# Will this change to a Trainium2 kernel pass its check?

The kernel runs 3 model parts in a row (glmedge, zamba, falcon3) on the 8 cores of one Trainium2 chip. It is written with Tile and Bass and kept as a source tree under src/, which a build step joins into one file. The check builds it, runs it in the instruction-level simulator with the race detector on, and compares the outputs with a reference. The source before the change passes.

## The change

~~~diff
--- a/src/common/consts.py
+++ b/src/common/consts.py
@@ -1,18 +1,17 @@
 from src.common.types import BF16, F32, OP
 PLAN = [
-    ("ident", "const", 0, [128, 128], BF16), ("identf", "const", 256, [128, 128], F32), ("tri", "const", 768, [128, 128], F32),
-    ("onesf", "const", 1280, [128, 128], F32), ("ones", "const", 1792, [128, 128], BF16), ("mask", "const", 2048, [128, 128], BF16),
+    ("ident", "const", 0, [128, 128], BF16), ("identf", "const", 256, [128, 128], F32), ("tri", "const", 768, [128, 128], BF16),
+    ("ones", "const", 1792, [128, 128], BF16), ("mask", "const", 2048, [128, 128], BF16),
     ("maskT", "const", 2304, [128, 128], BF16), ("perm", "const", 2560, [128, 128], BF16), ("pick", "const", 2816, [128, 8, 128], BF16),
     ("eps6", "const", 6112, [128, 1], F32), ("eps5", "const", 6144, [128, 1], F32),
 ]
-IDENT, PERM, TRI, MASKS, PICK, QM = 10, 12, 3, 5, 9, 10
+IDENT, PERM, TRI, MASKS, PICK, QM = 9, 11, 3, 5, 9, 10
 def emit(k):
     dve, pool, s, t = k.dve, k.pool, k.s, k.t
     done = lambda i: i.then_inc(s.const_dve, 1)
     made = lambda i: i.then_inc(s.const_pool, 1)
     made(pool.memset(t.identf[:], 0.0))
     done(dve.memset(t.ones[:], 1.0))
-    done(dve.memset(t.onesf[:], 1.0))
     done(dve.memset(t.mask[:], 0.0))
     done(dve.memset(t.maskT[:], 0.0))
     done(dve.memset(t.cosd[:], 1.0))
@@ -28,8 +27,8 @@
     to, of = (a[:, 0:64].rearrange("p (i two) -> p i two", two=2) for a in (t.perm, t.ident))
     done(dve.tensor_scalar(out=to[:, :, 0], in0=of[:, :, 1], scalar1=-1.0, scalar2=None, op0=OP.mult))
     done(dve.tensor_copy(to[:, :, 1], of[:, :, 0]))
-    pool.wait_ge(s.const_dve, 4)
-    made(pool.affine_select(out=t.tri[:], in_=t.onesf[:], compare_op=OP.is_ge, fill=0.0, base=0, pattern=[[1, 128]], channel_multiplier=-1))
+    pool.wait_ge(s.const_dve, 3)
+    made(pool.affine_select(out=t.tri[:], in_=t.ones[:], compare_op=OP.is_ge, fill=0.0, base=0, pattern=[[1, 128]], channel_multiplier=-1))
     made(pool.affine_select(out=t.mask[:], in_=t.mask[:], compare_op=OP.is_ge, fill=-1e30, base=0, pattern=[[-1, 128]], channel_multiplier=1))
     made(pool.affine_select(out=t.maskT[:], in_=t.maskT[:], compare_op=OP.is_ge, fill=-1e30, base=0, pattern=[[1, 128]], channel_multiplier=-1))
     made(pool.memset(t.pick[:], 0.0))
--- a/src/common/sems.py
+++ b/src/common/sems.py
@@ -8,9 +8,9 @@
     oproj_pe oproj_dve oproj_act ss_pe ss_dve
     ffn_pe ffn_dve ffn_act down_pe down_dve down_act add_pe x2_dve x2_act
     zc_dve zc_act zp_pe zu_dve dt_pe dt_dve dt_act run_pe run_dve run_tp run_act
-    cv_pe cv_act cv_dve lk_pe lk_act vd_pe vd_dve z_pe zs_dve z_dve z_act
+    cv_pe cv_act cv_dve lk_pe lk_act vd_pe vd_dve z_pe zs_dve z_dve z_act z_pool
     fd_pe fd_act fd_dve mx_pe gt_dve gt_act zo_pe zo_dve zo_act x3_dve
-    kt_pe kt_dve kt_act fx_dve fx_act fx_pool fx_pe x3_here fin_here
+    kt_pe kt_dve kt_act fx_dve fx_act fx_pe x3_here fin_here
     out_pe out_act y_sent yo_done sent told entered
     end_pe end_act end_dve end_pool
 """
--- a/src/falcon3/attend.py
+++ b/src/falcon3/attend.py
@@ -5,7 +5,7 @@
     t, s = k.t, k.s
     k.pe.wait_ge(s.const_pool, consts.QM)
     k.pe.wait_ge(s.kt_dve, 8)
-    k.pe.wait_ge(s.fx_dve, 10)
+    k.pe.wait_ge(s.fx_dve, 9)
     for i in range(4):
         for c in range(2):
             for n in range(4):
@@ -15,29 +15,29 @@
     t, s, ps = k.t, k.s, k.bank[1][:, 0:257]
     stat = [t.fstat[:, i:i + 1] for i in range(4)]
     k.dve.wait_ge(s.fx_pe, 3)
-    softmax.shift(k, ps, stat, config.SCALE, s.fx_dve, 10)
-    k.act.wait_ge(s.fx_dve, 12)
+    softmax.shift(k, ps, stat, config.SCALE, s.fx_dve, 9)
+    k.act.wait_ge(s.fx_dve, 11)
     softmax.exponent(k, t.fp[:, 0:257], ps, stat[1], stat[2], config.SCALE).then_inc(s.fx_act, 1)
-    k.dve.wait_ge(s.fx_act, 5)
-    softmax.divide(k, [(t.fp[:, 0:257], stat[3])], stat, s.fx_dve, 12)
+    k.dve.wait_ge(s.fx_act, 6)
+    softmax.divide(k, [(t.fp[:, 0:257], stat[3])], stat, s.fx_dve, 11)
 def turn(k):
     t, s = k.t, k.s
     half, row = k.bank[1].bitcast(BF16), k.bank[1][:, 128:256]
-    k.pe.wait_ge(s.fx_dve, 14)
+    k.pe.wait_ge(s.fx_dve, 13)
     for h in range(2):
         k.pe.transpose(half[:, h * 128:(h + 1) * 128], t.fp[:, h * 128:(h + 1) * 128], t.ident[:])
     k.pe.matmul(row, t.fp[:, 256:257].to_broadcast([128, 128]), t.ident[:], start=True, stop=True).then_inc(s.fx_pe, 1)
     k.dve.wait_ge(s.fx_pe, 4)
     k.dve.tensor_copy(t.fpT[:].rearrange("p h n j -> p (h n j)"), half[:, 0:256]).then_inc(s.fx_dve, 1)
     k.dve.tensor_copy(t.fpb[:].rearrange("p n j -> p (n j)"), row).then_inc(s.fx_dve, 1)
-    k.dve.wait_ge(s.fx_dve, 16)
+    k.dve.wait_ge(s.fx_dve, 15)
     wide = [128, 4, 4, 2]
     for c in range(2):
         k.dve.tensor_tensor(out=t.fnew[:, c], in0=t.fa[:, 6 + c, :].rearrange("p (n i) -> p n i", n=4).unsqueeze(3).to_broadcast(wide),
                             in1=t.fpb[:, :, 0:8].rearrange("p n (i g) -> p n i g", g=2), op=OP.mult).then_inc(s.fx_dve, 1)
 def mix(k):
     t, s, ps = k.t, k.s, k.bank[1]
-    k.pe.wait_ge(s.fx_dve, 16)
+    k.pe.wait_ge(s.fx_dve, 15)
     for i in range(2):
         k.pe.wait_ge(s.full[plan.V[i]], plan.FULL_V[i])
     for c in range(2):
@@ -47,7 +47,7 @@
                 last = k.pe.matmul(ps[:, 32 * c + 2 * b:32 * c + 2 * b + 2], cache[:, h, c * 128:(c + 1) * 128], t.fpT[:, h, b // 4, i:i + 2], start=h == 0, stop=h == 1)
     last.then_inc(s.fx_pe, 1)
     k.dve.wait_ge(s.fx_pe, 5)
-    k.dve.wait_ge(s.fx_dve, 18)
+    k.dve.wait_ge(s.fx_dve, 17)
     flat = lambda a: a.rearrange("p c n i g -> p (c n i g)")
     k.dve.tensor_tensor(out=t.fmT[:].rearrange("p c b g -> p (c b g)"), in0=flat(t.fnew[:]), in1=ps[:, 0:64], op=OP.add).then_inc(s.fx_dve, 1)
 
--- a/src/falcon3/final.py
+++ b/src/falcon3/final.py
@@ -6,11 +6,10 @@
     k.dve.wait_ge(s.fin_here, 16)
     for i in range(2):
         k.dve.tensor_tensor(out=t.fsum[:, i, :], in0=two(t.fin[:, 4 * i:4 * i + 2, :]), in1=two(t.fin[:, 4 * i + 2:4 * i + 4, :]), op=OP.add).then_inc(s.fx_dve, 1)
-    k.dve.wait_ge(s.fx_dve, 22)
+    k.dve.wait_ge(s.fx_dve, 21)
     a, b = (t.fsum[:, i, :].rearrange("p (h n i) -> p n h i", h=2, n=16) for i in range(2))
     k.dve.tensor_tensor(out=t.fy[:], in0=a, in1=b, op=OP.add).then_inc(s.fx_dve, 1)
-    k.pe.wait_ge(s.fx_dve, 23)
-    k.pe.wait_ge(s.z_dve, 3)
+    k.pe.wait_ge(s.fx_dve, 22)
     k.pe.wait_ge(s.fd_act, 12)
     for j, bank in enumerate(BANKS):
         ps = k.bank[bank].bitcast(BF16)
--- a/src/falcon3/oproj.py
+++ b/src/falcon3/oproj.py
@@ -3,7 +3,7 @@
 from src.falcon3 import config, plan
 def project(k):
     t, s, ps = k.t, k.s, k.bank[1]
-    k.pe.wait_ge(s.fx_dve, 19)
+    k.pe.wait_ge(s.fx_dve, 18)
     for i in range(2):
         k.pe.wait_ge(s.full[plan.O[i]], plan.FULL_O[i])
     for n in range(16):
@@ -12,7 +12,7 @@
     last.then_inc(s.fx_pe, 1)
     k.dve.wait_ge(s.fx_pe, 6)
     four = lambda a: a.rearrange("p (r m i) -> p r m i", r=8, m=2)
-    k.dve.scalar_tensor_tensor(out=four(t.part[:]), in0=t.xr[:, :, 64:96].rearrange("p r (m i) -> p r m i", m=2), scalar=config.SHARE, in1=four(ps[:, 0:256]), op0=OP.mult, op1=OP.add).then_inc(s.fx_dve, 1)
-    k.pool.wait_ge(s.fx_dve, 20)
+    k.dve.scalar_tensor_tensor(out=four(t.part[:]), in0=t.xr[:, :, 32:64].rearrange("p r (m i) -> p r m i", m=2), scalar=config.SHARE, in1=four(ps[:, 0:256]), op0=OP.mult, op1=OP.add).then_inc(s.fx_dve, 1)
+    k.pool.wait_ge(s.fx_dve, 19)
     exchange.to_all(k, t.fin[:], t.part[:], s.fin_here, s.sent)
 
--- a/src/falcon3/plan.py
+++ b/src/falcon3/plan.py
@@ -2,9 +2,9 @@
 S5, S4 = 5 * 8192, 4 * 8192
 PLAN = [
     ("kT", "keys", 0, [128, 16, 2, 258], BF16), ("qm", "keys", 16512, [128, 2, 4, 136], BF16), ("yo", "keys", 0, [32, 2048], BF16),
-    ("m_x3", "message", 16000, [128, 8, 96], BF16), ("xr", "message", 14464, [128, 8, 96], BF16),
+    ("m_x3", "message", 16000, [128, 8, 64], BF16), ("xr", "message", 14464, [128, 8, 64], BF16),
     ("fin", "weights", S4, [128, 8, 256], BF16),
-    ("sx", "weights", S5, [128, 2, 2, 16], BF16), ("rx", "weights", S5 + 3776, [128, 2, 2, 16], BF16), ("fsq", "weights", S5 + 128, [128, 2, 32], BF16), ("fss", "weights", S5 + 256, [128, 16], F32),
+    ("fsq", "weights", S5 + 3776, [128, 8, 2, 16], BF16),
     ("frs", "weights", S5 + 320, [128, 16], F32), ("fa", "weights", S5 + 384, [128, 8, 16], F32), ("ft", "weights", S5 + 896, [128, 2, 3, 16], F32),
     ("fp", "weights", S5 + 1280, [128, 258], BF16), ("fpT", "weights", S5 + 1824, [128, 2, 4, 32], BF16), ("fpb", "weights", S5 + 2336, [128, 4, 32], F32),
     ("fnew", "weights", S5 + 2848, [128, 2, 4, 4, 2], F32), ("fmT", "weights", S5 + 3104, [128, 2, 16, 2], BF16), ("fstat", "weights", S5 + 3232, [128, 4], F32),
--- a/src/falcon3/qkv.py
+++ b/src/falcon3/qkv.py
@@ -1,13 +1,17 @@
 from src.common import matmul, norm, stream, vectors
-from src.common.types import AF, AX, F32, OP
+from src.common.types import AF, OP
 from src.falcon3 import config, plan
-def statistics(k):
-    t, s = k.t, k.s
-    k.dve.wait_ge(s.x3_here, 16)
-    k.dve.tensor_reduce(out=t.fss[:], in_=t.xr[:, :, 32:64].bitcast(F32).rearrange("p r i -> p i r"), axis=AX.X, op=OP.add).then_inc(s.fx_dve, 1)
-    k.act.wait_ge(s.fx_dve, 3)
-    k.act.activation(t.frs[:], t.fss[:], AF.Ln, bias=norm.eps_tile(k, config.EPS)[:], scale=1.0 / config.FEATURES).then_inc(s.fx_act, 1)
-    k.act.wait_ge(s.fx_act, 3)
+def squares(k):
+    k.act.wait_ge(k.s.x3_here, 16)
+    k.act.activation(k.t.fsq[:].rearrange("p r m i -> p r (m i)"), k.t.xr[:, :, 32:64], AF.Square).then_inc(k.s.fx_act, 1)
+def _statistics(k):
+    t, s, ps = k.t, k.s, k.bank[5][:, 448:464]
+    k.pe.wait_ge(s.out_act, 4)
+    k.pe.wait_ge(s.fx_act, 3)
+    matmul.run(k, ps, [(t.ones[:], t.fsq[:, r, m, :]) for r in range(8) for m in range(2)]).then_inc(s.fx_pe, 1)
+    k.act.wait_ge(s.fx_pe, 1)
+    k.act.activation(t.frs[:], ps, AF.Ln, bias=norm.eps_tile(k, config.EPS)[:], scale=1.0 / config.FEATURES).then_inc(s.fx_act, 1)
+    k.act.wait_ge(s.fx_act, 4)
     k.act.activation(t.frs[:], t.frs[:], AF.Exp, scale=-0.5).then_inc(s.fx_act, 1)
 def _weights(k, name, c0, c):
     if name == "q":
@@ -25,19 +29,21 @@
     for i, (name, c0) in enumerate(config.BLOCKS):
         pairs = [(_weights(k, name, c0, c), t.xr[:, c // 2, c % 2 * 16:c % 2 * 16 + 16]) for c in range(16)]
         last = matmul.run(k, k.bank[1][:, 16 * i:16 * i + 16], pairs)
+        if i == 2:
+            _statistics(k)
     last.then_inc(s.fx_pe, 1)
 def rotate(k):
     t, s = k.t, k.s
     cos, sin = (t.vec[:, c:c + 1] for c in (vectors.COS, vectors.SIN))
     step = lambda i: i.then_inc(s.fx_dve, 1)
     k.dve.wait_ge(s.fx_pe, 2)
-    k.dve.wait_ge(s.fx_act, 4)
+    k.dve.wait_ge(s.fx_act, 5)
     step(k.dve.tensor_tensor(out=t.fa[:], in0=k.bank[1][:, 0:128].rearrange("p (n i) -> p n i", n=8), in1=t.frs[:].unsqueeze(1).to_broadcast([128, 8, 16]), op=OP.mult))
-    k.dve.wait_ge(s.fx_dve, 4)
+    k.dve.wait_ge(s.fx_dve, 3)
     lo, hi = t.fa[:, 0:3, :], t.fa[:, 3:6, :]
     step(k.dve.tensor_scalar(out=t.ft[:, 0], in0=hi, scalar1=sin, scalar2=None, op0=OP.mult))
     step(k.dve.tensor_scalar(out=t.ft[:, 1], in0=lo, scalar1=sin, scalar2=None, op0=OP.mult))
-    k.dve.wait_ge(s.fx_dve, 6)
+    k.dve.wait_ge(s.fx_dve, 5)
     k.dve.wait_ge(s.kt_act, 8)
     for c, (x, op) in enumerate(((lo, OP.subtract), (hi, OP.add))):
         q = t.qm[:, c].rearrange("p n (b s) -> p s (n b)", s=34)[:, 0:2, :]
--- a/src/falcon3/tokens.py
+++ b/src/falcon3/tokens.py
@@ -1,35 +1,17 @@
 from src.common import exchange, vectors
-from src.common.types import AF, F32, OP
+from src.common.types import OP
 def emit(k):
-    t, s, ps = k.t, k.s, k.bank[5][:, 448:480]
+    t, s = k.t, k.s
     tok = t.x3[:, :, 0:64].rearrange("p m (i two) -> p m i two", two=2)[:, :, :, 1]
-    halves = lambda a: a.rearrange("p m (h i) -> p m h i", h=2)
-    by_half = lambda a: a.rearrange("p h m i -> p m h i")
-    gain = t.vec[:, vectors.FA:vectors.FA + 2].unsqueeze(2).to_broadcast([128, 2, 32])
-    k.dve.wait_ge(s.z_pe, 3)
+    out, shape = t.m_x3[:].rearrange("p (d h) (w m i) -> p d h w m i", d=4, w=2, m=2), [128, 4, 2, 16]
+    half = lambda h: tok[:, :, 16 * h:16 * h + 16].unsqueeze(1).to_broadcast(shape)
+    gain = t.vec[:, vectors.FA:vectors.FA + 2].unsqueeze(1).unsqueeze(3).to_broadcast(shape)
     k.dve.wait_ge(s.x3_dve, 2)
-    k.dve.tensor_tensor(out=by_half(t.sx[:]), in0=halves(tok), in1=halves(gain), op=OP.mult).then_inc(s.fx_dve, 1)
-    k.act.wait_ge(s.z_pe, 3)
     k.act.wait_ge(s.x3_dve, 2)
-    k.act.activation(t.fsq[:], tok, AF.Square).then_inc(s.fx_act, 1)
-    k.pe.wait_ge(s.fx_act, 1)
-    k.pe.wait_ge(s.x3_dve, 2)
-    for m in range(2):
-        last = k.pe.matmul(ps, t.ones[:], t.fsq[:, m, :], start=m == 0, stop=m == 1)
-    last.then_inc(s.fx_pe, 1)
-    k.pool.wait_ge(s.x3_dve, 2)
-    k.pool.tensor_copy(by_half(t.rx[:]), halves(tok)).then_inc(s.fx_pool, 1)
-    out = t.m_x3[:].rearrange("p (d h) c -> p d h c", d=4)
-    four = lambda a, n: a.unsqueeze(1).to_broadcast([128, 4, 2, n])
-    flat = lambda a: a.rearrange("p h m i -> p h (m i)")
-    k.dve.wait_ge(s.fx_dve, 1)
-    k.dve.tensor_copy(out[:, :, :, 0:32], four(flat(t.sx[:]), 32)).then_inc(s.fx_dve, 1)
-    k.act.wait_ge(s.fx_pe, 1)
-    k.act.copy(out[:, :, :, 32:64].bitcast(F32), four(ps.rearrange("p (h i) -> p h i", h=2), 16)).then_inc(s.fx_act, 1)
-    k.pool.wait_ge(s.fx_pool, 1)
-    k.pool.tensor_copy(out[:, :, :, 64:96], four(flat(t.rx[:]), 32)).then_inc(s.fx_pool, 1)
+    for h in range(2):
+        k.dve.tensor_tensor(out=out[:, :, h, 0], in0=half(h), in1=gain, op=OP.mult).then_inc(s.fx_dve, 1)
+        k.act.copy(out[:, :, h, 1], half(h)).then_inc(s.fx_act, 1)
     k.pool.wait_ge(s.fx_dve, 2)
     k.pool.wait_ge(s.fx_act, 2)
-    k.pool.wait_ge(s.fx_pool, 2)
     exchange.to_each(k, t.xr[:], t.m_x3[:], s.x3_here, s.sent)
 
--- a/src/schedule.py
+++ b/src/schedule.py
@@ -68,73 +68,74 @@
     project.spread(k, 2)
     project.scale(k, 2)
     project.gate_scale(k, 1)
+    for part in range(2):
+        project.gate(k, 2, part)
     down.store(k, 2)
     dt.run(k)
+    project.gate_scale(k, 2)
     for i in range(4):
         conv.convolve(k, i)
+        if i:
+            project.gate_tanh(k, i - 1)
     dt.turn(k)
     for i in range(4, 6):
         conv.convolve(k, i)
+    k.act.preload_act_table_set(norm.TABLE)
     link.products(k)
 def zamba_back(k):
     turn = lambda *which: [keys.turn(k, i) for i in which]
+    project.gate_silu(k, 0)
     for g in range(2):
         scan.fade(k, 0, g, 0)
-    for r in range(3):
-        link.values(k, r)
-    project.gate_silu(k, 0)
-    for part in range(2):
-        project.gate(k, 2, part)
-    scan.mix(k, 0, 0)
-    scan.mix(k, 0, 1)
-    project.gate_scale(k, 2)
+    link.values(k, 0)
+    scan.fade(k, 1, 0, 0)
+    for g in range(2):
+        scan.mix(k, 0, g)
     gate.emit(k, 0)
-    for r in range(2):
-        scan.fade(k, 1, 0, r)
-        turn(r)
+    link.values(k, 1)
+    scan.fade(k, 1, 0, 1)
     zoproj.project(k, 0, FRONT)
     gate.sums(k, 0)
     zoproj.project(k, 0, REAR)
+    project.gate_silu(k, 1)
+    link.values(k, 2)
+    for r in range(2):
+        scan.fade(k, 1, 1, r)
+    for g in range(2):
+        scan.mix(k, 1, g)
+    gate.emit(k, 1)
+    turn(0, 1, 2, 3)
     for b in range(3):
         outputs.arrived(k, 0, b)
-    for r in range(2):
-        scan.fade(k, 1, 1, r)
-        turn(2 + r)
-    project.gate_silu(k, 1)
-    project.gate_silu(k, 2)
-    k.act.preload_act_table_set(norm.TABLE)
-    scan.mix(k, 1, 0)
-    scan.mix(k, 1, 1)
-    gate.emit(k, 1)
-    turn(4, 5, 6, 7, 8, 9, 10, 11)
+    zoproj.project(k, 1, FRONT)
+    gate.sums(k, 1)
     zoproj.add(k, 0)
     tokens.emit(k)
-    zoproj.project(k, 1, FRONT)
+    zoproj.project(k, 1, REAR)
+    project.gate_silu(k, 2)
     for r in range(3):
         scan.fade(k, 2, 0, r)
-        turn(12 + r)
-    turn(15)
-    gate.sums(k, 1)
-    zoproj.project(k, 1, REAR)
-    fqkv.statistics(k)
+        turn(4 + 2 * r, 5 + 2 * r)
+    zoproj.store(k, 0)
+    turn(10, 11, 12, 13, 14, 15)
+    fqkv.squares(k)
     fqkv.project(k)
-    fqkv.rotate(k)
-    zoproj.store(k, 0)
     scan.mix(k, 2, 0)
     scan.fade(k, 2, 1, 0)
+    fqkv.rotate(k)
+    scan.fade(k, 2, 1, 1)
     attend.scores(k)
     attend.weigh(k)
-    for r in (1, 2):
-        scan.fade(k, 2, 1, r)
+    scan.fade(k, 2, 1, 2)
+    attend.turn(k)
     scan.mix(k, 2, 1)
+    attend.mix(k)
     gate.emit(k, 2)
-    attend.turn(k)
-    attend.mix(k)
     zoproj.project(k, 2, FRONT)
     gate.sums(k, 2)
-    outputs.arrived(k, 1, 0)
     zoproj.project(k, 2, REAR)
     foproj.project(k)
+    outputs.arrived(k, 1, 0)
     zoproj.add(k, 1)
     zoproj.store(k, 1)
     zoproj.add(k, 2)
--- a/src/zamba/conv.py
+++ b/src/zamba/conv.py
@@ -4,8 +4,8 @@
     t, s = k.t, k.s
     k.pe.wait_ge(s.zu_dve, 6)
     k.pe.wait_ge(s.ss_dve, 6)
-    if i == 1:
-        k.pe.wait_ge(s.zs_dve, 2)
+    if i < 2:
+        k.pe.wait_ge(s.zs_dve, 2 + i)
     if i < 2:
         q = slice(64 * i, 64 * i + 64)
         ps = k.bank[6 + i][0:64, 0:384]
--- a/src/zamba/dt.py
+++ b/src/zamba/dt.py
@@ -26,16 +26,21 @@
     k.dve.wait_ge(s.dt_dve, 4)
     k.dve.wait_ge(s.zc_act, 1)
     k.dve.scalar_tensor_tensor(out=t.da[:], in0=t.dt[:], scalar=-1.0, in1=t.ea[:].unsqueeze(1).to_broadcast([128, 3, 8]), op0=OP.mult, op1=OP.mult).then_inc(s.dt_dve, 1)
+    for i, (out, one, other) in enumerate(((t.dp[:, :, 0], t.da, None), (t.dr[:], t.da, t.dp[:, :, 0]), (t.dp[:, :, 1], t.dr, None), (t.dp[:, :, 2], t.dr, t.dp[:, :, 1]))):
+        k.dve.wait_ge(s.dt_dve, 5 + i)
+        ins = k.dve.tensor_copy(out, one[:]) if other is None else k.dve.tensor_tensor(out=out, in0=one[:], in1=other, op=OP.subtract)
+        ins.then_inc(s.dt_dve, 1)
     k.dve.tensor_scalar(out=t.dh[:], in0=t.dt[:], scalar1=config.HALF, scalar2=None, op0=OP.mult).then_inc(s.dt_dve, 1)
 def run(k):
     t, s, ps = k.t, k.s, k.bank[4]
-    k.pe.wait_ge(s.dt_dve, 5)
+    k.pe.wait_ge(s.dt_dve, 9)
     for b in range(3):
-        for r in range(b + 1):
-            last = k.pe.matmul(ps[:, 32 + 8 * b:40 + 8 * b], t.tri[:] if r == b else t.onesf[:], t.da[:, r, :], start=r == 0, stop=r == b)
+        pairs = [(t.tri[:] if r == b else t.ones[:], t.dp[:, r, i]) for r in range(b + 1) for i in range(3)]
+        last = matmul.run(k, ps[:, 32 + 8 * b:40 + 8 * b], pairs)
     last.then_inc(s.run_pe, 1)
     sums, parts = ps[:, 32:56].rearrange("p (b h) -> p b h", b=3), t.split[:, 0]
     k.dve.wait_ge(s.run_pe, 1)
+    k.dve.wait_ge(s.dt_dve, 10)
     k.dve.tensor_copy(parts[:, :, 0:8], sums).then_inc(s.run_dve, 1)
     k.dve.wait_ge(s.run_dve, 1)
     k.dve.tensor_tensor(out=t.dr[:], in0=sums, in1=parts[:, :, 0:8], op=OP.subtract).then_inc(s.run_dve, 1)
--- a/src/zamba/gate.py
+++ b/src/zamba/gate.py
@@ -2,27 +2,17 @@
 from src.common.types import AF, F32, OP
 from src.zamba import config
 def emit(k, b):
-    t, s, cols = k.t, k.s, slice(b * 128, (b + 1) * 128)
-    four = lambda a: a.rearrange("p (j t) -> p j t", j=4)
-    wide = lambda a: a.unsqueeze(2).to_broadcast([128, 4, 128])
-    k.dve.wait_ge(s.zc_dve, 26)
-    k.dve.wait_ge(s.cv_pe, 6)
-    k.dve.wait_ge(s.gt_dve, 4 * b)
-    k.dve.tensor_tensor(out=four(t.skipv[:]), in0=t.uT[:, :, cols], in1=wide(t.skip[:]), op=OP.mult).then_inc(s.gt_dve, 1)
+    t, s = k.t, k.s
     k.dve.wait_ge(s.mx_pe, 2 * b + 2)
-    k.dve.wait_ge(s.gt_dve, 4 * b + 1)
-    k.dve.tensor_tensor(out=t.ga[:], in0=k.bank[4][:], in1=t.skipv[:], op=OP.add).then_inc(s.gt_dve, 1)
-    k.dve.wait_ge(s.gt_dve, 4 * b + 2)
-    k.dve.wait_ge(s.z_dve, b + 1)
-    k.dve.wait_ge(s.gt_act, b)
-    k.dve.tensor_tensor(out=t.gg[:], in0=t.ga[:], in1=t.sz[:, b % 2, :], op=OP.mult).then_inc(s.gt_dve, 1)
-    k.dve.wait_ge(s.gt_dve, 4 * b + 3)
+    k.dve.wait_ge(s.z_pool, b + 1)
     if b == 0:
         k.dve.wait_ge(s.sent, 16 * 9)
     elif b == 2:
         k.dve.wait_ge(s.zo_pe, 4)
-    k.dve.tensor_tensor(out=t.mg[:, b % 2], in0=four(t.gg[:]), in1=wide(t.go[:]), op=OP.mult).then_inc(s.gt_dve, 1)
-    k.act.wait_ge(s.gt_dve, 4 * b + 3)
+    k.dve.tensor_tensor(out=t.mg[:, b % 2].rearrange("p j t -> p (j t)"), in0=k.bank[4][:], in1=t.zg[:, b, :], op=OP.mult).then_inc(s.gt_dve, 1)
+    k.dve.wait_ge(s.gt_act, b)
+    k.dve.tensor_tensor(out=t.gg[:], in0=k.bank[4][:], in1=t.zs[:, b, :], op=OP.mult).then_inc(s.gt_dve, 1)
+    k.act.wait_ge(s.gt_dve, 2 * b + 2)
     k.act.wait_ge(s.ss_pe, 6 + b)
     k.act.activation(t.gq[:].rearrange("p j t -> p (j t)"), t.gg[:], AF.Square, scale=config.HALF).then_inc(s.gt_act, 1)
 def sums(k, b):
@@ -31,11 +21,10 @@
     if b == 0:
         k.pe.wait_ge(s.bc_act, 9)
         k.pe.wait_ge(s.out_act, 3)
+    elif b == 1:
+        k.pe.wait_ge(s.ss_dve, 7)
     else:
-        k.pe.wait_ge(s.bc_act, 10)
-        k.pe.wait_ge(s.x3_dve, 1)
-        k.pe.wait_ge(s.fx_act, 2)
-        k.pe.wait_ge(s.out_act, 2 + b)
+        k.pe.wait_ge(s.fx_act, 4)
     norm.partial(k, k.t.gq[:], ps)
     k.dve.wait_ge(s.ss_pe, 7 + b)
     k.dve.wait_ge(s.part_sent[(3 + b) % 2], 16 * ((3 + b) // 2))
--- a/src/zamba/link.py
+++ b/src/zamba/link.py
@@ -17,7 +17,7 @@
         last = k.pe.transpose(half[:, b * 128:(b + 1) * 128], t.uT[:, b, r * 128:(r + 1) * 128], t.ident[:])
     last.then_inc(s.vd_pe, 1)
     k.dve.wait_ge(s.vd_pe, r + 1)
-    k.dve.wait_ge(s.dt_dve, 6)
+    k.dve.wait_ge(s.dt_dve, 10)
     k.dve.tensor_tensor(out=t.vd[:, r, :].rearrange("p (h e) -> p h e", e=64), in0=half[:, 0:512].rearrange("p (h e) -> p h e", e=64),
                         in1=t.dh[:, r, :].unsqueeze(2).to_broadcast([128, 8, 64]), op=OP.mult).then_inc(s.vd_dve, 1)
 
--- a/src/zamba/oproj.py
+++ b/src/zamba/oproj.py
@@ -7,8 +7,7 @@
         for i in range(2):
             k.pe.wait_ge(s.full[plan.O[i]], plan.FULL_O[i])
         k.pe.wait_ge(s.lk_act, 3)
-    k.pe.wait_ge(s.gt_dve, 4 * b + 4)
-    k.pe.wait_ge(s.zs_dve, 3)
+    k.pe.wait_ge(s.gt_dve, 2 * b + 1)
     weights = lambda j: stream.view(k, plan.O[j // 2], 2, 2048)[:, j % 2, :]
     partial.groups(k, 3 + b, b, span, (6, 7), weights, [t.mg[:, b % 2, j, :] for j in range(4)], (s.zo_pe, s.zo_act, s.zo_dve))
     if span[-1] < 3:
@@ -24,8 +23,7 @@
     k.act.wait_ge(s.recv[exchange.ZPART][b], 16)
     norm.gathered(k, 9 + b, exchange.sums(k, exchange.ZPART, b), config.INNER, config.EPS)
     k.pe.wait_ge(s.recv[exchange.ZPART][b], 16)
-    k.pe.wait_ge(s.ss_dve, (7, 9, 9)[b])
-    k.pe.wait_ge(s.out_act, 3 + b)
+    k.pe.wait_ge(*((s.ss_dve, 8), (s.ss_dve, 9), (s.out_act, 5))[b])
     partial.add(k, exchange.ZPART, b, ps[:, 0:256])
     norm.spread(k, 9 + b, 5, 27 + 3 * b, first=256)
     k.dve.wait_ge(s.bc_act, 10 + b)
@@ -35,7 +33,6 @@
     k.dve.tensor_tensor(out=t.x3[:, :, cols], in0=t.zy[:], in1=t.x2[:, :, cols], op=OP.add).then_inc(s.x3_dve, 1)
 def store(k, b):
     k.pe.wait_ge(k.s.x3_dve, 2 * b + 2)
-    k.pe.wait_ge(k.s.ss_dve, (8, 9, 9)[b])
     outputs.turn(k, 1, b, k.t.x3, k.bank[5][:])
     outputs.send(k, 1, b)
 
--- a/src/zamba/plan.py
+++ b/src/zamba/plan.py
@@ -1,8 +1,7 @@
 from src.common.types import BF16, F32
 PLAN = [
-    ("diag", "scratch", 0, [128, 5, 4, 128], BF16), ("sz", "scratch", 2048, [128, 2, 512], BF16),
-    ("zs", "gather", 20576, [128, 2, 512], BF16),
-    ("skipv", "scratch", 4096, [128, 512], BF16),
+    ("diag", "scratch", 0, [128, 5, 4, 128], BF16), ("zs", "gather", 20576, [128, 3, 512], BF16),
+    ("dp", "scratch", 21248, [128, 3, 3, 8], BF16), ("dskip", "scratch", 22016, [128, 4, 128], BF16), ("zg", "scratch", 24064, [128, 3, 512], BF16),
     ("u", "scratch", 5120, [128, 5, 388], BF16), ("pz", "scratch", 5120, [128, 4, 512], BF16),
     ("uT", "scratch", 9216, [128, 4, 384], BF16), ("pg", "scratch", 12288, [64, 2, 384], BF16), ("link", "scratch", 13824, [128, 3, 384], BF16),
     ("vd", "scratch", 16128, [128, 3, 512], BF16), ("ez", "scratch", 19200, [128, 2, 512], BF16),
@@ -10,7 +9,7 @@
     ("zy", "state", 3072, [128, 2, 128], F32), ("nrun", "state", 4096, [128, 384], BF16), ("th", "state", 4864, [128, 512], BF16),
     ("dx", "state", 5888, [128, 3, 8], F32), ("dl", "state", 5984, [128, 3, 8], F32), ("dt", "state", 6080, [128, 3, 8], F32),
     ("dh", "state", 6176, [128, 3, 8], F32), ("da", "state", 6272, [128, 3, 8], F32), ("dr", "state", 6368, [128, 3, 8], F32),
-    ("split", "state", 6464, [128, 2, 3, 24], BF16), ("ea", "state", 6752, [128, 8], F32), ("skip", "state", 6784, [128, 4], BF16),
+    ("split", "state", 6464, [128, 2, 3, 24], BF16), ("ea", "state", 6752, [128, 8], F32), ("skip", "state", 6784, [128, 4], F32),
     ("go", "state", 6816, [128, 4], BF16), ("run", "state", 6848, [128, 384], BF16),
     ("mg", "message", 0, [128, 2, 4, 128], BF16),
     ("x3", "message", 12928, [128, 2, 384], BF16),
--- a/src/zamba/prep.py
+++ b/src/zamba/prep.py
@@ -22,6 +22,9 @@
         rows = slice(64 * i, 64 * i + 64)
         made(k.dve.tensor_scalar(out=t.skip[rows, :], in0=heads[rows, :, i], scalar1=config.HALF, scalar2=None, op0=OP.mult))
     made(k.dve.tensor_scalar(out=t.go[:], in0=t.vec[:, vectors.GO:vectors.GO + 4], scalar1=config.HALF, scalar2=None, op0=OP.mult))
+    k.dve.wait_ge(s.zc_dve, 25)
+    for j in range(4):
+        made(k.dve.tensor_scalar(out=t.dskip[:, j, :], in0=t.ident[:], scalar1=t.skip[:, j:j + 1], scalar2=None, op0=OP.mult))
     k.act.wait_ge(s.x2_dve, 7)
     k.act.activation(t.ea[:], t.heads[:, 1, :], AF.Exp).then_inc(s.zc_act, 1)
 
--- a/src/zamba/project.py
+++ b/src/zamba/project.py
@@ -1,6 +1,7 @@
 from src.common import exchange, matmul, norm, stream
 from src.common.types import AF, OP
 from src.zamba import config, plan
+GATE = (7, 6, 7)
 def _weights(k, slots, c, cols):
     return stream.view(k, slots[c // 8], 8, 512)[:, c % 8, cols]
 def _x(k, c, b):
@@ -44,32 +45,28 @@
         if b == 0:
             for i in range(2):
                 k.pe.wait_ge(s.full[plan.Z[i]], plan.FULL_Z[i])
-        k.pe.wait_ge(s.x2_dve, 4)
-        k.pe.wait_ge(s.ss_dve, 5)
-        k.pe.wait_ge(s.zs_dve, b)
-        if b == 2:
-            k.pe.wait_ge(s.lk_act, 3)
+        k.pe.wait_ge(s.x2_dve, (4, 7, 4)[b])
+        k.pe.wait_ge(s.ss_dve, (5, 6, 5)[b])
+        k.pe.wait_ge(s.zs_dve, b // 2)
     for j in (2 * part, 2 * part + 1):
-        last = matmul.run(k, k.bank[7][:, j * 128:(j + 1) * 128], [(_weights(k, plan.Z, c, slice(j * 128, j * 128 + 128)), _x(k, c, b)) for c in range(16)])
+        last = matmul.run(k, k.bank[GATE[b]][:, j * 128:(j + 1) * 128], [(_weights(k, plan.Z, c, slice(j * 128, j * 128 + 128)), _x(k, c, b)) for c in range(16)])
     if part:
         last.then_inc(s.z_pe, 1)
+def _four(a):
+    return a.rearrange("p (j t) -> p j t", j=4)
 def gate_scale(k, b):
     t, s = k.t, k.s
     k.dve.wait_ge(s.z_pe, b + 1)
     k.dve.wait_ge(s.x2_dve, 9)
-    if b == 2:
-        k.dve.wait_ge(s.z_dve, 1)
-    k.dve.tensor_tensor(out=t.zs[:, b % 2, :].rearrange("p (j t) -> p j t", j=4), in0=k.bank[7].rearrange("p (j t) -> p j t", j=4),
-                        in1=t.bc[:, b, :].unsqueeze(1).to_broadcast([128, 4, 128]), op=OP.mult).then_inc(s.zs_dve, 1)
+    k.dve.tensor_tensor(out=_four(t.zs[:, b, :]), in0=_four(k.bank[GATE[b]]), in1=t.bc[:, b, :].unsqueeze(1).to_broadcast([128, 4, 128]), op=OP.mult).then_inc(s.zs_dve, 1)
+def gate_tanh(k, b):
+    k.act.wait_ge(k.s.zs_dve, b + 1)
+    k.act.activation(k.t.zg[:, b, :], k.t.zs[:, b, :], AF.Tanh, scale=config.HALF).then_inc(k.s.z_act, 1)
 def gate_silu(k, b):
     t, s = k.t, k.s
-    k.act.wait_ge(s.zs_dve, b + 1)
-    k.act.wait_ge(s.cv_dve, 6)
-    k.act.wait_ge(s.z_dve, b)
-    k.act.activation(t.th[:], t.zs[:, b % 2, :], AF.Tanh, scale=config.HALF).then_inc(s.z_act, 1)
     k.dve.wait_ge(s.z_act, b + 1)
-    k.dve.wait_ge(s.cv_pe, 6)
-    if b == 2:
-        k.dve.wait_ge(s.gt_dve, 3)
-    k.dve.scalar_tensor_tensor(out=t.sz[:, b % 2, :], in0=t.th[:], scalar=1.0, in1=t.zs[:, b % 2, :], op0=OP.add, op1=OP.mult).then_inc(s.z_dve, 1)
+    k.dve.scalar_tensor_tensor(out=t.zs[:, b, :], in0=t.zg[:, b, :], scalar=1.0, in1=t.zs[:, b, :], op0=OP.add, op1=OP.mult).then_inc(s.z_dve, 1)
+    k.pool.wait_ge(s.z_dve, b + 1)
+    k.pool.wait_ge(s.zc_dve, 26)
+    k.pool.tensor_tensor(out=_four(t.zg[:, b, :]), in0=_four(t.zs[:, b, :]), in1=t.go[:].unsqueeze(2).to_broadcast([128, 4, 128]), op=OP.mult).then_inc(s.z_pool, 1)
 
--- a/src/zamba/scan.py
+++ b/src/zamba/scan.py
@@ -36,14 +36,17 @@
 def mix(k, b, g):
     t, s = k.t, k.s
     if g == 0:
-        k.pe.wait_ge(s.vd_dve, 3)
-        if b > 0:
-            k.pe.wait_ge(s.gt_dve, 4 * b - 2)
+        k.pe.wait_ge(s.zc_dve, 30)
+        k.pe.wait_ge(s.cv_dve, 6)
+        k.pe.wait_ge(s.vd_dve, b + 1)
+        k.pe.wait_ge(s.gt_dve, 2 * b)
+        for j in range(4):
+            k.pe.matmul(k.bank[4][:, j * 128:(j + 1) * 128], t.dskip[:, j, :], t.uT[:, j, b * 128:(b + 1) * 128], start=j == 0, stop=False)
     k.pe.wait_ge(s.fd_dve, tile(b, g, b) + 1)
     for i in range(4):
         h = 4 * g + i
         out = k.bank[4][64 * (h % 2):64 * (h % 2) + 64, h // 2 * 128:h // 2 * 128 + 128]
         for r in range(b + 1):
-            last = k.pe.matmul(out, t.vd[:, r, h * 64:(h + 1) * 64], t.pz[:, tile(b, g, r) % 4, i * 128:(i + 1) * 128], start=r == 0, stop=r == b)
+            last = k.pe.matmul(out, t.vd[:, r, h * 64:(h + 1) * 64], t.pz[:, tile(b, g, r) % 4, i * 128:(i + 1) * 128], start=False, stop=h >= 6 and r == b)
     last.then_inc(s.mx_pe, 1)
 
~~~

## Review

Open hazards: pz ring and bank 4 under the new fade, values and mix order; bank 4 start flag on j 0 alone; fsq bytes past S5 + 3776; counts of zc_dve. How does src/zamba/scan.py guard pz, ez and bank 4?

~~~text
$ cat -n src/zamba/scan.py | sed -n '1,48p'
1	from src.common import consts
2	from src.common.types import AF, OP
3	def tile(b, g, r):
4	    return (b + 1) * (b + g) + r
5	def group_of(q):
6	    b = 0 if q < 2 else 1 if q < 6 else 2
7	    return 2 * b + (q - b * (b + 1)) // (b + 1)
8	def fade(k, b, g, r):
9	    t, s, q = k.t, k.s, tile(b, g, r)
10	    ps, cols, row = k.bank[2 + q % 2], slice(b * 128, b * 128 + 128), slice(r * 128, r * 128 + 128)
11	    if q == 0:
12	        k.pe.wait_ge(s.run_act, 2)
13	        k.pe.wait_ge(s.const_pool, consts.PICK)
14	    if q < 2:
15	        k.pe.wait_ge(s.cv_dve, 5 + q)
16	    else:
17	        k.pe.wait_ge(s.fd_act, q - 1)
18	    for i in range(4):
19	        pick, out = t.pick[:, 4 * g + i, :], ps[:, i * 128:(i + 1) * 128]
20	        k.pe.matmul(out, pick, t.run[:, cols], start=True, stop=False)
21	        last = k.pe.matmul(out, t.nrun[:, row], pick, start=False, stop=r < b)
22	        if r == b:
23	            last = k.pe.matmul(out, t.ident[:], t.maskT[:], start=False, stop=True)
24	    last.then_inc(s.fd_pe, 1)
25	    k.act.wait_ge(s.fd_pe, q + 1)
26	    k.act.wait_ge(s.fd_dve, max(q - 1, 0))
27	    k.act.activation(t.ez[:, q % 2, :], ps[:], AF.Exp).then_inc(s.fd_act, 1)
28	    k.dve.wait_ge(s.fd_act, q + 1)
29	    k.dve.wait_ge(s.lk_act, 3)
30	    if q < 4:
31	        k.dve.wait_ge(s.cv_pe, 6)
32	    else:
33	        k.dve.wait_ge(s.mx_pe, group_of(q - 4) + 1)
34	    k.dve.tensor_tensor(out=t.pz[:, q % 4, :].rearrange("p (i t) -> p i t", i=4), in0=t.ez[:, q % 2, :].rearrange("p (i t) -> p i t", i=4),
35	                        in1=t.link[:, r, cols].unsqueeze(1).to_broadcast([128, 4, 128]), op=OP.mult).then_inc(s.fd_dve, 1)
36	def mix(k, b, g):
37	    t, s = k.t, k.s
38	    if g == 0:
39	        k.pe.wait_ge(s.vd_dve, 3)
40	        if b > 0:
41	            k.pe.wait_ge(s.gt_dve, 4 * b - 2)
42	    k.pe.wait_ge(s.fd_dve, tile(b, g, b) + 1)
43	    for i in range(4):
44	        h = 4 * g + i
45	        out = k.bank[4][64 * (h % 2):64 * (h % 2) + 64, h // 2 * 128:h // 2 * 128 + 128]
46	        for r in range(b + 1):
47	            last = k.pe.matmul(out, t.vd[:, r, h * 64:(h + 1) * 64], t.pz[:, tile(b, g, r) % 4, i * 128:(i + 1) * 128], start=r == 0, stop=r == b)
48	    last.then_inc(s.mx_pe, 1)
~~~

Which banks and waits does src/zamba/link.py use in values and products, now that values(1) and values(2) come after the mixes of block 0?

~~~text
$ cat -n src/zamba/link.py | sed -n '1,22p'
1	from src.common.types import AF, BF16, OP
2	from src.zamba import config
3	def products(k):
4	    t, s = k.t, k.s
5	    k.pe.wait_ge(s.cv_dve, 2)
6	    places = [k.bank[6][:, 0:384], k.bank[7][:, 0:256], k.bank[7][:, 256:384]]
7	    for r in range(3):
8	        k.pe.matmul(places[r], t.pg[:, 0, r * 128:(r + 1) * 128], t.pg[:, 1, r * 128:], start=True, stop=True).then_inc(s.lk_pe, 1)
9	    for r in range(3):
10	        k.act.wait_ge(s.lk_pe, (1, 3, 3)[r])
11	        k.act.activation(t.link[:, r, r * 128:], places[r], AF.Copy, scale=config.HALF * config.HALF).then_inc(s.lk_act, 1)
12	def values(k, r):
13	    t, s, half = k.t, k.s, k.bank[(0, 1, 4)[r]].bitcast(BF16)
14	    k.pe.wait_ge(s.cv_dve, 6)
15	    k.pe.wait_ge(s.run_act, 2)
16	    for b in range(4):
17	        last = k.pe.transpose(half[:, b * 128:(b + 1) * 128], t.uT[:, b, r * 128:(r + 1) * 128], t.ident[:])
18	    last.then_inc(s.vd_pe, 1)
19	    k.dve.wait_ge(s.vd_pe, r + 1)
20	    k.dve.wait_ge(s.dt_dve, 6)
21	    k.dve.tensor_tensor(out=t.vd[:, r, :].rearrange("p (h e) -> p h e", e=64), in0=half[:, 0:512].rearrange("p (h e) -> p h e", e=64),
22	                        in1=t.dh[:, r, :].unsqueeze(2).to_broadcast([128, 8, 64]), op=OP.mult).then_inc(s.vd_dve, 1)
~~~

In src/zamba/gate.py before the change, which columns does sums use and what does it wait for?

~~~text
$ cat -n src/zamba/gate.py | sed -n '1,42p'
1	from src.common import norm
2	from src.common.types import AF, F32, OP
3	from src.zamba import config
4	def emit(k, b):
5	    t, s, cols = k.t, k.s, slice(b * 128, (b + 1) * 128)
6	    four = lambda a: a.rearrange("p (j t) -> p j t", j=4)
7	    wide = lambda a: a.unsqueeze(2).to_broadcast([128, 4, 128])
8	    k.dve.wait_ge(s.zc_dve, 26)
9	    k.dve.wait_ge(s.cv_pe, 6)
10	    k.dve.wait_ge(s.gt_dve, 4 * b)
11	    k.dve.tensor_tensor(out=four(t.skipv[:]), in0=t.uT[:, :, cols], in1=wide(t.skip[:]), op=OP.mult).then_inc(s.gt_dve, 1)
12	    k.dve.wait_ge(s.mx_pe, 2 * b + 2)
13	    k.dve.wait_ge(s.gt_dve, 4 * b + 1)
14	    k.dve.tensor_tensor(out=t.ga[:], in0=k.bank[4][:], in1=t.skipv[:], op=OP.add).then_inc(s.gt_dve, 1)
15	    k.dve.wait_ge(s.gt_dve, 4 * b + 2)
16	    k.dve.wait_ge(s.z_dve, b + 1)
17	    k.dve.wait_ge(s.gt_act, b)
18	    k.dve.tensor_tensor(out=t.gg[:], in0=t.ga[:], in1=t.sz[:, b % 2, :], op=OP.mult).then_inc(s.gt_dve, 1)
19	    k.dve.wait_ge(s.gt_dve, 4 * b + 3)
20	    if b == 0:
21	        k.dve.wait_ge(s.sent, 16 * 9)
22	    elif b == 2:
23	        k.dve.wait_ge(s.zo_pe, 4)
24	    k.dve.tensor_tensor(out=t.mg[:, b % 2], in0=four(t.gg[:]), in1=wide(t.go[:]), op=OP.mult).then_inc(s.gt_dve, 1)
25	    k.act.wait_ge(s.gt_dve, 4 * b + 3)
26	    k.act.wait_ge(s.ss_pe, 6 + b)
27	    k.act.activation(t.gq[:].rearrange("p j t -> p (j t)"), t.gg[:], AF.Square, scale=config.HALF).then_inc(s.gt_act, 1)
28	def sums(k, b):
29	    s, ps = k.s, k.bank[5][:, 384 + b:385 + b]
30	    k.pe.wait_ge(s.gt_act, b + 1)
31	    if b == 0:
32	        k.pe.wait_ge(s.bc_act, 9)
33	        k.pe.wait_ge(s.out_act, 3)
34	    else:
35	        k.pe.wait_ge(s.bc_act, 10)
36	        k.pe.wait_ge(s.x3_dve, 1)
37	        k.pe.wait_ge(s.fx_act, 2)
38	        k.pe.wait_ge(s.out_act, 2 + b)
39	    norm.partial(k, k.t.gq[:], ps)
40	    k.dve.wait_ge(s.ss_pe, 7 + b)
41	    k.dve.wait_ge(s.part_sent[(3 + b) % 2], 16 * ((3 + b) // 2))
42	    k.dve.tensor_copy(k.t.m_part[:, (3 + b) % 2, :, 256:258].bitcast(F32), ps.unsqueeze(1).to_broadcast([128, 8, 1])).then_inc(s.ss_dve, 1)
~~~

link.values(2) writes bank 4 and its read by DVE is counted by vd_dve 3, yet the new mix(1, 0) waits for vd_dve 2 and fd_dve 4, neither of which stands after that read. Where in lib/concourse is the race detector?

~~~text
$ grep -rnE 'race.?(detect|check|condition)|detect_race|RaceDetect|class .*Race' lib/concourse
(library or docs, not printed)
~~~

What do the docs say of the start flag of a matmul: does it clear one region written, or the whole PSUM bank, so that start on j 0 alone in bank 4 is enough?

~~~text
$ grep -rnE '(start ?= ?True|start flag|start=|pending.zero|zero.region|has_written|accumulat.*(bank|start))' docs
(library or docs, not printed)
~~~

Which falcon3 tiles lie after S5 + 3776 in src/falcon3/plan.py, where fsq now takes 8 x 2 x 16 x 2 = 512 bytes and rx took 2 x 2 x 16 x 2 = 128?

~~~text
$ cat -n src/falcon3/plan.py | sed -n '1,14p'
1	from src.common.types import BF16, F32
2	S5, S4 = 5 * 8192, 4 * 8192
3	PLAN = [
4	    ("kT", "keys", 0, [128, 16, 2, 258], BF16), ("qm", "keys", 16512, [128, 2, 4, 136], BF16), ("yo", "keys", 0, [32, 2048], BF16),
5	    ("m_x3", "message", 16000, [128, 8, 96], BF16), ("xr", "message", 14464, [128, 8, 96], BF16),
6	    ("fin", "weights", S4, [128, 8, 256], BF16),
7	    ("sx", "weights", S5, [128, 2, 2, 16], BF16), ("rx", "weights", S5 + 3776, [128, 2, 2, 16], BF16), ("fsq", "weights", S5 + 128, [128, 2, 32], BF16), ("fss", "weights", S5 + 256, [128, 16], F32),
8	    ("frs", "weights", S5 + 320, [128, 16], F32), ("fa", "weights", S5 + 384, [128, 8, 16], F32), ("ft", "weights", S5 + 896, [128, 2, 3, 16], F32),
9	    ("fp", "weights", S5 + 1280, [128, 258], BF16), ("fpT", "weights", S5 + 1824, [128, 2, 4, 32], BF16), ("fpb", "weights", S5 + 2336, [128, 4, 32], F32),
10	    ("fnew", "weights", S5 + 2848, [128, 2, 4, 4, 2], F32), ("fmT", "weights", S5 + 3104, [128, 2, 16, 2], BF16), ("fstat", "weights", S5 + 3232, [128, 4], F32),
11	    ("part", "weights", S5 + 3264, [128, 256], BF16), ("fsum", "keys", 4096, [128, 2, 512], F32), ("fy", "keys", 8192, [128, 16, 2, 16], BF16),
12	]
13	K, V, Q, WK, WV, O = (8, 9), (3, 2), (10, 0), 11, 1, (8, 9)
14	FULL_K, FULL_V, FULL_Q, FULL_WK, FULL_WV, FULL_O = (64, 64), (96, 96), (64, 96), 32, 96, (96, 96)
~~~

The docs show that a start flag clears the written bits of the whole bank in the quadrants written, so start on j 0 suffices; fsq ends at S5 + 4288, past part's end at S5 + 3776, with no other tile of falcon3's plan there. In src/zamba/prep.py, at which count do skip and go stand?

~~~text
$ cat -n src/zamba/prep.py | sed -n '1,26p'
1	from src.common import vectors
2	from src.common.types import AF, OP
3	from src.zamba import config
4	def emit(k):
5	    t, s = k.t, k.s
6	    made = lambda i: i.then_inc(s.zc_dve, 1)
7	    k.dve.wait_ge(s.ffn_dve, 15)
8	    k.dve.wait_ge(s.own_act, 2)
9	    for b in range(5):
10	        for j in range(4):
11	            col = vectors.TAPS + 4 * b + j
12	            made(k.dve.tensor_scalar(out=t.diag[:, b, j, :], in0=t.ident[:], scalar1=t.vec[:, col:col + 1], scalar2=None, op0=OP.mult))
13	    made(k.dve.memset(t.u[:, :, 0:4], 0.0))
14	def factors(k):
15	    t, s = k.t, k.s
16	    made = lambda i: i.then_inc(s.zc_dve, 1)
17	    k.dve.wait_ge(s.x2_dve, 7)
18	    made(k.dve.memset(t.run[:], 0.0))
19	    made(k.dve.memset(t.nrun[:], 0.0))
20	    heads = t.heads[:, 2, :].rearrange("p (b two) -> p b two", two=2)
21	    for i in range(2):
22	        rows = slice(64 * i, 64 * i + 64)
23	        made(k.dve.tensor_scalar(out=t.skip[rows, :], in0=heads[rows, :, i], scalar1=config.HALF, scalar2=None, op0=OP.mult))
24	    made(k.dve.tensor_scalar(out=t.go[:], in0=t.vec[:, vectors.GO:vectors.GO + 4], scalar1=config.HALF, scalar2=None, op0=OP.mult))
25	    k.act.wait_ge(s.x2_dve, 7)
26	    k.act.activation(t.ea[:], t.heads[:, 1, :], AF.Exp).then_inc(s.zc_act, 1)
~~~

Which banks does src/falcon3/keys.py use in turn, with which waits, now that turns start after mix of block 1?

~~~text
$ cat -n src/falcon3/keys.py | sed -n '1,24p'
1	from src.common import stream
2	from src.common.types import BF16
3	from src.falcon3 import plan
4	def turn(k, b):
5	    t, s, i = k.t, k.s, b // 8
6	    half = k.bank[b % 2].bitcast(BF16)
7	    if b == 0:
8	        k.pe.wait_ge(s.vd_dve, 2)
9	    if b % 8 == 0:
10	        k.pe.wait_ge(s.full[plan.K[i]], plan.FULL_K[i])
11	    if b > 1:
12	        k.pe.wait_ge((s.kt_dve, s.kt_act)[b % 2], b // 2)
13	    cache = stream.view(k, plan.K[i], 8, 2, 256)[:, b % 8]
14	    for c in range(2):
15	        for h in range(2):
16	            last = k.pe.transpose(half[:, (2 * c + h) * 128:(2 * c + h + 1) * 128], cache[:, h, c * 128:(c + 1) * 128], t.ident[:])
17	    last.then_inc(s.kt_pe, 1)
18	    out, of = t.kT[:, b, :, 0:256], half[:, 0:512].rearrange("p (c s) -> p c s", c=2)
19	    if b % 2 == 0:
20	        k.dve.wait_ge(s.kt_pe, b + 1)
21	        k.dve.tensor_copy(out, of).then_inc(s.kt_dve, 1)
22	    else:
23	        k.act.wait_ge(s.kt_pe, b + 1)
24	        k.act.copy(out, of).then_inc(s.kt_act, 1)
~~~

What do the stubs of the race detector say of accesses to PSUM, of a bank conflict between engines and of how order is established?

~~~text
$ cat -n lib/concourse/race_detector.pyi | sed -n '36,115p'
(library or docs, not printed)
~~~

Counts hold: skip 25, go 26, dskip 30. By its stub, the detector reports unordered accesses of two engines to one PSUM bank when they share a 32-partition quadrant. Which lines of src/ wait on vd_dve or vd_pe, and could any order PE behind DVE's read of bank 4 in values(2)?

~~~text
$ grep -rnE 'vd_dve|vd_pe|fd_dve|fd_act' src
src/common/sems.py:11:    cv_pe cv_act cv_dve lk_pe lk_act vd_pe vd_dve z_pe zs_dve z_dve z_act
src/common/sems.py:12:    fd_pe fd_act fd_dve mx_pe gt_dve gt_act zo_pe zo_dve zo_act x3_dve
src/zamba/link.py:18:    last.then_inc(s.vd_pe, 1)
src/zamba/link.py:19:    k.dve.wait_ge(s.vd_pe, r + 1)
src/zamba/link.py:22:                        in1=t.dh[:, r, :].unsqueeze(2).to_broadcast([128, 8, 64]), op=OP.mult).then_inc(s.vd_dve, 1)
src/zamba/scan.py:17:        k.pe.wait_ge(s.fd_act, q - 1)
src/zamba/scan.py:26:    k.act.wait_ge(s.fd_dve, max(q - 1, 0))
src/zamba/scan.py:27:    k.act.activation(t.ez[:, q % 2, :], ps[:], AF.Exp).then_inc(s.fd_act, 1)
src/zamba/scan.py:28:    k.dve.wait_ge(s.fd_act, q + 1)
src/zamba/scan.py:35:                        in1=t.link[:, r, cols].unsqueeze(1).to_broadcast([128, 4, 128]), op=OP.mult).then_inc(s.fd_dve, 1)
src/zamba/scan.py:39:        k.pe.wait_ge(s.vd_dve, 3)
src/zamba/scan.py:42:    k.pe.wait_ge(s.fd_dve, tile(b, g, b) + 1)
src/falcon3/final.py:14:    k.pe.wait_ge(s.fd_act, 12)
src/falcon3/keys.py:8:        k.pe.wait_ge(s.vd_dve, 2)
~~~

The list shows vd_dve waited on in scan.py line 39 and keys.py line 8, whose turn(0) follows both mixes of block 1 in the new order. The fd_act and fd_dve waits before mix(1, 0) reach 4, which fade(1, 0, 1) supplies before values(2). Does the check report a data race on bank 4?

## Verdict

1. The change spreads link.values among the mixes, folds the skip term into bank 4 and relaxes scan.py line 39 from vd_dve 3 to b + 1.
2. link.py line 13 puts values(2) in bank 4; lines 19 to 22 let DVE read it and raise vd_dve to 3. Before, mix(0, 0) waited for 3.
3. Now mix(1, 0) writes bank 4 on PE after zc_dve 30, cv_dve 6, vd_dve 2 and gt_dve 2. Between values(2) and it PE passes fades 4 and 5, which wait for fd_act 3 and 4 (scan.py line 17). fd_act 4 and fd_dve 4 come from tile 3, fade(1, 0, 1), ahead of values(2). keys.turn stands after the mixes of block 1. Nothing orders DVE's read before the dskip matmul.
4. Closed: start on j 0 clears the bits of the whole bank; gate.sums(0) waits for gt_act 1, so values(2) itself follows the read by gate.emit(0); fsq ends at S5 + 4288, clear of part; counts 25, 26 and 30 fit.
5. Open: final.py's later waits were not read; a fault there is likely absent.
6. The bank 4 race weighs most and likely fires.

Forecast: data race.

## The check

~~~text
tile_stack_glmedge_zamba_falcon3.py: 46 modules, 1636 lines
E   concourse.bass_interp.WorkerRaceCondition: Worker process crashed during simulation: 1 (exit code 1), 2 (exit code 1), 3 (exit code 1), 4 (exit code 1), 5 (exit code 1), 6 (exit code 1), 7 (exit code 1), 8 (exit code 1)
E   Worker 1 raised bass_rust.PsumBankConflict: PSUM bank conflict (core 0): DVE READ(psum) and the earlier PE WRITE(psum) both use PSUM bank 4, partitions 0-31, and nothing orders them: the earlier instruction is PE instruction #2116 and engine DVE is only synchronized with PE instructions through #2092. Two engines may not access one 2048-byte PSUM bank within the same 32-partition quadrant at the same time, reads included and whether or not their bytes overlap (here partitions 0-127 on PE and 0-127 on DVE): the bank is one single-ported RAM per partition and the hardware does not arbitrate. On trn2 the NEFF runs to completion and NRT reports TRAINIUM_NC_ERROR_TYPE_PSUM_COLLISION (NRT_EXEC_COMPLETED_WITH_ERR, code 1004), a colliding read can return corrupted data and a colliding Activation or DVE write is mostly dropped; measured for every pairing of a PE write, an Activation read or write and a DVE read or write in one block, clean across quadrants and across banks. Order the two with a semaphore wait, or put them on different banks. (neuron-cc's scheduler fences such pairs, in a 
E   Prior Instruction I-3322 :  PE Matmult out=[dt.float32@psum_set+2432:[[4096, 128], [1, 128]]] in=[dt.bfloat16@timed_kernel/uT_157_set+1280:[[1536, 128], [1, 128]], dt.bfloat16@timed_kernel/dskip_153_set+384:[[512, 128], [1, 128]]] start_tensor_calc=False stop_tensor_calc=False tile_size=(128, 128) tile_position=(0, 0)  layer=timed_kernel
E   Current Instruction I-3278 : DVE TensorTensor wait:S[dt_dve]>=10 out=[dt.bfloat16@timed_kernel/vd_160_set+1024:[[1536, 128], [1, 512]]] in=[dt.bfloat16@psum_set+4096:[[8192, 128], [1, 512]], dt.float32@timed_kernel/dh_171_set+16:[[24, 128], [1, 8], [0, 64]]] op=AluOpType.mult  update:S[vd_dve]++1 layer=timed_kernel
E   Prior WRITE AP: PhysicalAccessPattern(ap=[[4096, 128], [1, 128]], offset=2432, dtype=dt.float32, dynamic_ap_info=None, memref='psum', memsetref='psum_set', shape_register=None, bass_ap=None)
E   Current READ AP: PhysicalAccessPattern(ap=[[8192, 128], [1, 512]], offset=4096, dtype=dt.bfloat16, dynamic_ap_info=None, memref='psum', memsetref='psum_set', shape_register=None, bass_ap=None)
E   Prior Instruction Traceback:
E     File "test_sim_stack_glmedge_zamba_falcon3.py", line 1161, in test_tile_stack_glmedge_zamba_falcon3
E       _rtest()
E     File "test_sim_stack_glmedge_zamba_falcon3.py", line 867, in test_tile_stack_glmedge_zamba_falcon3
E       _ret = tile_stack_glmedge_zamba_falcon3_kernel(tc, ins, outs)
E     File "src/main.py:16, in tile_stack_glmedge_zamba_falcon3_kernel
E       schedule__run(tc, ins, outs)
E     File "src/schedule.py:153, in schedule__run
E       schedule__zamba_back(k)
E     File "src/schedule.py:105, in schedule__zamba_back
E       zamba_scan__mix(k, 1, g)
E     File "src/zamba/scan.py:44, in zamba_scan__mix
E       k.pe.matmul(k.bank[4][:, j * 128:(j + 1) * 128], t.dskip[:, j, :], t.uT[:, j, b * 128:(b + 1) * 128], start=j == 0, stop=False)
E   Current Instruction Traceback:
E     File "test_sim_stack_glmedge_zamba_falcon3.py", line 1161, in test_tile_stack_glmedge_zamba_falcon3
E       _rtest()
E     File "test_sim_stack_glmedge_zamba_falcon3.py", line 867, in test_tile_stack_glmedge_zamba_falcon3
E       _ret = tile_stack_glmedge_zamba_falcon3_kernel(tc, ins, outs)
E     File "src/main.py:16, in tile_stack_glmedge_zamba_falcon3_kernel
E       schedule__run(tc, ins, outs)
E     File "src/schedule.py:153, in schedule__run
E       schedule__zamba_back(k)
E     File "src/schedule.py:101, in schedule__zamba_back
E       zamba_link__values(k, 2)
E     File "src/zamba/link.py:21, in zamba_link__values
E       k.dve.tensor_tensor(out=t.vd[:, r, :].rearrange("p (h e) -> p h e", e=64), in0=half[:, 0:512].rearrange("p (h e) -> p h e", e=64),
E   (The other workers' errors are in this exception's `raised`, and on stderr.)
1 failed
~~~

## Finding the cause

The run reported a conflict on bank 4 between the dskip matmul of mix(1, 0) and DVE's read in values(2). How do the waits of mix stand now in src/zamba/scan.py?

~~~text
$ cat -n src/zamba/scan.py | sed -n '36,52p'
36	def mix(k, b, g):
37	    t, s = k.t, k.s
38	    if g == 0:
39	        k.pe.wait_ge(s.zc_dve, 30)
40	        k.pe.wait_ge(s.cv_dve, 6)
41	        k.pe.wait_ge(s.vd_dve, b + 1)
42	        k.pe.wait_ge(s.gt_dve, 2 * b)
43	        for j in range(4):
44	            k.pe.matmul(k.bank[4][:, j * 128:(j + 1) * 128], t.dskip[:, j, :], t.uT[:, j, b * 128:(b + 1) * 128], start=j == 0, stop=False)
45	    k.pe.wait_ge(s.fd_dve, tile(b, g, b) + 1)
46	    for i in range(4):
47	        h = 4 * g + i
48	        out = k.bank[4][64 * (h % 2):64 * (h % 2) + 64, h // 2 * 128:h // 2 * 128 + 128]
49	        for r in range(b + 1):
50	            last = k.pe.matmul(out, t.vd[:, r, h * 64:(h + 1) * 64], t.pz[:, tile(b, g, r) % 4, i * 128:(i + 1) * 128], start=False, stop=h >= 6 and r == b)
51	    last.then_inc(s.mx_pe, 1)
~~~

Line 41 of src/zamba/scan.py waits for vd_dve b + 1, which is 2 for block 1, one short of the count raised by DVE's read of bank 4 in values(2). Does the kernel pass once blocks 1 and 2 wait for 3?

The message names a PE write of bank 4 at scan.py line 44, the dskip matmul of mix(1, 0), and a DVE read of bank 4 at link.py line 21, in values(2), with nothing ordering them. link.py line 13 gives values(2) bank 4, and its DVE read raises vd_dve to 3. The changed schedule runs values(2) just before the last two fades and the mixes of block 1, while scan.py line 41 waits for vd_dve b + 1 = 2 in block 1, which values(1) already meets. The fades between wait for fd_act 3 and 4, and both come from work ahead of values(2). The change set it off by turning the wait for 3 into b + 1. Block 0 needs 1 alone, because values(2) comes after it.

~~~diff
--- a/src/zamba/scan.py
+++ b/src/zamba/scan.py
@@ -38,7 +38,7 @@
     if g == 0:
         k.pe.wait_ge(s.zc_dve, 30)
         k.pe.wait_ge(s.cv_dve, 6)
-        k.pe.wait_ge(s.vd_dve, b + 1)
+        k.pe.wait_ge(s.vd_dve, (1, 3, 3)[b])
         k.pe.wait_ge(s.gt_dve, 2 * b)
         for j in range(4):
             k.pe.matmul(k.bank[4][:, j * 128:(j + 1) * 128], t.dskip[:, j, :], t.uT[:, j, b * 128:(b + 1) * 128], start=j == 0, stop=False)
~~~

The check likely passes: mix(1, 0) then follows DVE's read of bank 4 in values(2), and that DVE instruction stands ahead of the mix in the schedule without needing it, so the added wait likely closes no cycle. A further fault in lines that were not read would show only now.

~~~text
tile_stack_glmedge_zamba_falcon3.py: 46 modules, 1636 lines
Relative error of output 0 in the simulator: 4.443e-03
Relative error of output 1 in the simulator: 6.694e-03
Relative error of output 2 in the simulator: 7.747e-03
1 passed
~~~

## Why

In src/zamba/link.py, values(2) transposes into bank 4, and DVE's read of that bank raises vd_dve to 3. The changed src/schedule.py places values(2) between the mixes of block 0 and those of block 1, while line 41 of src/zamba/scan.py let mix(1, 0) go on at vd_dve 2, which values(1) supplies. The run reported PsumBankConflict on bank 4 between a dskip matmul of mix(1, 0) on PE and the DVE read in values(2), with nothing ordering them. With that wait set to (1, 3, 3)[b] and no other edit, the kernel passed, which isolates the short count.

In these runs, PE's first mix into bank 4 after values(2) held where it waited for vd_dve 3, the count raised by DVE's read of that bank, and failed where it waited for 2.

Read before the verdict: src/zamba/scan.py:1-48, src/zamba/link.py:1-22, src/zamba/gate.py:1-42, src/falcon3/plan.py:1-14, src/zamba/prep.py:1-26, src/falcon3/keys.py:1-24, lib/concourse/race_detector.pyi:36-115.
